# Will this change to a Trainium2 kernel pass its check?

The kernel runs 4 model parts in a row (deberta, fastc, griffin, zamba) on the 8 cores of one Trainium2 chip. It is written with Tile and Bass and kept as a source tree under src/, which a build step joins into one file. The check builds it, runs it in the instruction-level simulator with the race detector on, and compares the outputs with a reference. The source before the change passes.

## The change

~~~diff
--- a/src/common/sems.py
+++ b/src/common/sems.py
@@ -1,5 +1,5 @@
 from types import SimpleNamespace
-COUNTS = {"pe": 7, "act": 5, "dve": 7, "pool": 4}
+COUNTS = {"pe": 7, "act": 5, "dve": 8, "pool": 4}
 NORM = {"tallied": ("dve", 3), "rooted": ("pool", 0), "shifted": ("dve", 4), "centred_d": ("dve", 5), "centred_a": ("act", 3),
         "flipped": ("pe", 5), "fed_d": ("dve", 6), "fed_a": ("act", 4)}
 class Sems:
--- a/src/schedule.py
+++ b/src/schedule.py
@@ -117,46 +117,47 @@
 def zamba(g):
     z, sp = g.zamba, g.nc.sync
     g.nc.gpsimd.memset(z.raw[:, :, 0:3], 0.0)
-    with Exchange(g.tc, [*gr_sends.parts_outs(g, 0), *za_sends.enter_outs(g), *gr_sends.parts_outs(g, 1), gr_sends.y2(g, 0), *de_sends.rows_outs(g)]) as x:
+    outs = [*gr_sends.parts_outs(g, 0), *za_sends.enter_outs(g), *gr_sends.parts_outs(g, 1), gr_sends.y2(g, 0), *de_sends.rows_outs(g), gr_sends.y2(g, 1)]
+    with Exchange(g.tc, outs) as x:
         gr_mlp.wide(g, 0)
         gr_mlp.narrow(g, 0)
         gr_sends.parts(g, x, 0, 0)
         gr_mlp.wide(g, 1, za_load.Join(g, 31, range(0, 2), 1))
-        gr_mlp.narrow(g, 1, za_load.Join(g, 31, range(2, 4), 2))
         gr_mlp.add_up(g, 0)
         za_sends.features(g, x, 1)
         za_enter.squares(g, g.griffin.yt0)
         za_sends.squares(g, x, 2, z.sums)
         gr_mlp.by_rows(g, 0)
+        gr_mlp.narrow(g, 1, za_load.Join(g, 31, range(2, 4), 2))
         tables.fetch(g, ACT.Softplus)
+        za_load.finish_join(g, 31)
+        gr_sends.features(g, x, 0, 4)
         gr_sends.parts(g, x, 1, 3)
-        gr_sends.features(g, x, 0, 4)
         de_sends.rows(g, x, 5)
-    za_load.finish_join(g, 31)
-    za_load.join(g, 29)
-    stream.sent(g, 8.0)
-    za_close.residual(g)
-    stream.feed(g, 32, 33)
-    store(g, 2, slice(0, 256))
-    for i in range(2):
-        store(g, i, slice(0, 768))
-    za_enter.run(g, gr_mlp.Sum(g, 1, 3, 6, 3))
-    za_mix.run(g)
-    with Exchange(g.tc, [*za_sends.outs_outs(g), *za_sends.close_outs(g), gr_sends.y2(g, 1)]) as x:
+        stream.sent(g, 8.0)
+        za_close.residual(g)
+        stream.feed(g, 32, 33)
+        store(g, 2, slice(0, 256))
+        for i in range(2):
+            store(g, i, slice(0, 768))
+        za_enter.run(g, gr_mlp.Sum(g, 1, 3, 6, 3), za_load.Join(g, 29, range(4), 4, 6))
+        za_mix.run(g)
+        gr_mlp.by_rows(g, 1)
+        gr_sends.features(g, x, 1, 6)
+    with Exchange(g.tc, [*za_sends.outs_outs(g), *za_sends.close_outs(g)]) as x:
         za_close.project(g, 0)
         za_sends.outs(g, x, 0, 1)
         za_close.squares(g)
         za_sends.squares(g, x, 0, z.sums2)
         za_close.project(g, 1)
         za_sends.outs(g, x, 1, 2)
-        gr_mlp.by_rows(g, 1)
-        gr_sends.features(g, x, 1, 6)
         za_close.root(g)
         for n in range(3):
             za_close.finish(g, n)
             za_sends.columns(g, x, n, 3 + n)
-    store(g, 2, slice(256, 512))
-    for (q, cols, _), y in zip(za_close.PARTS, z.all_y):
+    for n, ((q, cols, _), y) in enumerate(zip(za_close.PARTS, z.all_y)):
         out = g.outs[3][q * 128 : (q + 1) * 128, :].rearrange("p (r c) -> p r c", r=8)
         sp.dma_start(out=out[:, :, cols], in_=y[:])
+        if n == 0:
+            store(g, 2, slice(256, 512))
 
--- a/src/zamba/enter.py
+++ b/src/zamba/enter.py
@@ -24,7 +24,7 @@
     dve.tensor_scalar(root, root, 1.0 / width, eps, ALU.mult, ALU.add).then_inc(added, 1)
     pool.wait_ge(added, 2)
     pool.tensor_tensor(root, root, g.c.root[:].to_broadcast([128, 2]), ALU.pow).then_inc(rooted, 1)
-def run(g, aside):
+def run(g, aside, join):
     nc, z, arena = g.nc, g.zamba, g.arena
     made, swept, spreads, timed, linked, turned = g.sem.pe[:6]
     curved, softened, faded = g.sem.act[:3]
@@ -48,7 +48,7 @@
         (faded, HEADS): [z.fade[:]],
         (turned, HEADS): [g.c.eye[:]],
         (valued, 2 * HEADS): [z.v[:], z.by[:], *arena.held(4, 5)],
-    } | aside.done()
+    } | aside.done() | join.done()
     with g.tc.tile_critical(name="za_in", done=done):
         clock.keep(g, 7, 8)
         for n in range(3):
@@ -64,6 +64,8 @@
                 sweep(g, n - 1, swept, scaled, curved)
             if n + 3 <= BLOCKS + HEADS:
                 make(g, n + 3, slots, made, scaled)
+            if 2 <= n <= 5:
+                join.chunk(n - 2)
             if n == 3:
                 steps(g, softened, stepped, timed)
             if n == 4:
--- a/src/zamba/load.py
+++ b/src/zamba/load.py
@@ -55,10 +55,11 @@
         dve.wait_ge(joined, 2)
         dve.tensor_tensor(z.w_dt[:], z.raw_dt[:, 0:K, :], z.raw_dt[:, K:, :], ALU.add).then_inc(joined, 1)
 class Join:
-    def __init__(self, g, n, chunks=range(4), first=0):
+    def __init__(self, g, n, chunks=range(4), on_act=0, on_dve=None):
         self.g, self.n, self.width, self.half = g, n, *((512, n - W_Z) if n < W_U else (U_COLS, n - W_U))
         self.chunks = chunks
-        self.scaled_b, (self.scaled_a, self.joined) = g.sem.act[first], g.sem.dve[first : first + 2]
+        first = on_act if on_dve is None else on_dve
+        self.scaled_b, (self.scaled_a, self.joined) = g.sem.act[on_act], g.sem.dve[first : first + 2]
     def chunk(self, i):
         nc, z, w, k = self.g.nc, self.g.zamba, stream.slot(self.g, self.n), self.chunks[i]
         part = lambda side: w[:, (side * 4 + k) * self.width : (side * 4 + k + 1) * self.width]
~~~

## Review

The diff moves za_enter.run, za_mix.run and the Griffin row work inside the first Exchange of zamba and gives run a join argument. In src/schedule.py around that hunk: in what order do the calls of the old zamba stand, and what runs before and after them?

~~~text
$ cat -n src/schedule.py | sed -n '95,165p'
95	    tables.fetch(g, ACT.Exp)
96	    za_load.prepare(g)
97	    gr_rows.residual(g)
98	    with Exchange(g.tc, gr_sends.mix_outs(g)) as x:
99	        gr_recur.run(g)
100	        gr_sends.mix(g, x)
101	    stream.sent(g, 1.0)
102	    stream.feed(g, 28, 28)
103	    za_load.join(g, 30)
104	    with Exchange(g.tc, gr_sends.rows_outs(g)) as x:
105	        gr_rows.run(g)
106	        gr_sends.rows(g, x)
107	    stream.sent(g, 5.0)
108	    tables.fetch(g, ACT.Gelu_apprx_tanh)
109	    stream.feed(g, 31, 31)
110	    stream.feed(g, 29, 29)
111	    za_load.join(g, 28)
112	def store(g, i, rows):
113	    y = g.y_all[i][:, :, :].rearrange("t r d -> t (r d)" if i == 2 else "r p f -> (r p) f")
114	    half = y.shape[1] // 2
115	    for cols in (slice(0, half), slice(half, 2 * half)):
116	        g.nc.sync.dma_start(out=g.outs[i][rows, cols], in_=y[rows, cols])
117	def zamba(g):
118	    z, sp = g.zamba, g.nc.sync
119	    g.nc.gpsimd.memset(z.raw[:, :, 0:3], 0.0)
120	    with Exchange(g.tc, [*gr_sends.parts_outs(g, 0), *za_sends.enter_outs(g), *gr_sends.parts_outs(g, 1), gr_sends.y2(g, 0), *de_sends.rows_outs(g)]) as x:
121	        gr_mlp.wide(g, 0)
122	        gr_mlp.narrow(g, 0)
123	        gr_sends.parts(g, x, 0, 0)
124	        gr_mlp.wide(g, 1, za_load.Join(g, 31, range(0, 2), 1))
125	        gr_mlp.narrow(g, 1, za_load.Join(g, 31, range(2, 4), 2))
126	        gr_mlp.add_up(g, 0)
127	        za_sends.features(g, x, 1)
128	        za_enter.squares(g, g.griffin.yt0)
129	        za_sends.squares(g, x, 2, z.sums)
130	        gr_mlp.by_rows(g, 0)
131	        tables.fetch(g, ACT.Softplus)
132	        gr_sends.parts(g, x, 1, 3)
133	        gr_sends.features(g, x, 0, 4)
134	        de_sends.rows(g, x, 5)
135	    za_load.finish_join(g, 31)
136	    za_load.join(g, 29)
137	    stream.sent(g, 8.0)
138	    za_close.residual(g)
139	    stream.feed(g, 32, 33)
140	    store(g, 2, slice(0, 256))
141	    for i in range(2):
142	        store(g, i, slice(0, 768))
143	    za_enter.run(g, gr_mlp.Sum(g, 1, 3, 6, 3))
144	    za_mix.run(g)
145	    with Exchange(g.tc, [*za_sends.outs_outs(g), *za_sends.close_outs(g), gr_sends.y2(g, 1)]) as x:
146	        za_close.project(g, 0)
147	        za_sends.outs(g, x, 0, 1)
148	        za_close.squares(g)
149	        za_sends.squares(g, x, 0, z.sums2)
150	        za_close.project(g, 1)
151	        za_sends.outs(g, x, 1, 2)
152	        gr_mlp.by_rows(g, 1)
153	        gr_sends.features(g, x, 1, 6)
154	        za_close.root(g)
155	        for n in range(3):
156	            za_close.finish(g, n)
157	            za_sends.columns(g, x, n, 3 + n)
158	    store(g, 2, slice(256, 512))
159	    for (q, cols, _), y in zip(za_close.PARTS, z.all_y):
160	        out = g.outs[3][q * 128 : (q + 1) * 128, :].rearrange("p (r c) -> p r c", r=8)
161	        sp.dma_start(out=out[:, :, cols], in_=y[:])
~~~

Lines 135 to 144 of src/schedule.py show run and mix after the first Exchange and join 29 ahead of run. The changed hunk of the diff calls join.chunk inside za_enter.run, so src/zamba/enter.py is read: which semaphores do the swept, made and scaled steps use, and which engine order surrounds iterations 2 to 5?

~~~text
$ cat -n src/zamba/enter.py | sed -n '1,80p'
1	from concourse import mybir
2	from src.common import clock, stream
3	from src.zamba import links
4	from src.zamba.config import BLOCKS, EPS, GET, HEADS, IN, K, PUT, T, TAPS
5	from src.zamba.plan import U_COLS, W_U, W_Z
6	ACT, ALU, AXIS = mybir.ActivationFunctionType, mybir.AluOpType, mybir.AxisListType
7	ORDER = (PUT, GET, 0, 1, 2, 3)
8	def squares(g, yt):
9	    nc, z, bank = g.nc, g.zamba, g.arena.bank(4)[:, 0:2]
10	    squared, summed, filed = g.sem.act[0], g.sem.pe[0], g.sem.dve[0]
11	    done = {(squared, 1): [yt[:]], (summed, 1): [z.sq[:], z.ones[:]], (filed, 1): [z.sums[:], *g.arena.held(4)]}
12	    with g.tc.tile_critical(name="za_squares", done=done):
13	        nc.scalar.activation(z.sq[:], yt[:], ACT.Square).then_inc(squared, 1)
14	        nc.tensor.wait_ge(squared, 1)
15	        for q in range(2):
16	            last = nc.tensor.matmul(bank[:, q : q + 1], lhsT=z.sq[:, q * 128 : (q + 1) * 128], rhs=z.ones[:, 0:1], start=True, stop=True)
17	        last.then_inc(summed, 1)
18	        nc.vector.wait_ge(summed, 1)
19	        nc.vector.tensor_copy(z.sums[:], bank).then_inc(filed, 1)
20	def root_of(g, sums, root, width, eps, added, rooted):
21	    dve, pool = g.nc.vector, g.nc.gpsimd
22	    dve.tensor_reduce(root, sums.rearrange("p r q -> p q r"), AXIS.X, ALU.add).then_inc(added, 1)
23	    dve.wait_ge(added, 1)
24	    dve.tensor_scalar(root, root, 1.0 / width, eps, ALU.mult, ALU.add).then_inc(added, 1)
25	    pool.wait_ge(added, 2)
26	    pool.tensor_tensor(root, root, g.c.root[:].to_broadcast([128, 2]), ALU.pow).then_inc(rooted, 1)
27	def run(g, aside):
28	    nc, z, arena = g.nc, g.zamba, g.arena
29	    made, swept, spreads, timed, linked, turned = g.sem.pe[:6]
30	    curved, softened, faded = g.sem.act[:3]
31	    added, scaled, stepped, masked, gapped, valued = g.sem.dve[:6]
32	    rooted = g.sem.pool[0]
33	    slots = [stream.slot(g, n) for n in (W_U, W_U + 1, W_Z, W_Z + 1)]
34	    done = {
35	        (made, 1 + BLOCKS + HEADS): [z.h[:], z.w_dt[:], *(s[:] for s in slots)],
36	        (swept, BLOCKS): [z.raw[:], z.taps[:]],
37	        (spreads, 3): [z.ones[:], g.c.ones[:], z.sel[:], z.dt[:]],
38	        (curved, BLOCKS + 1): [z.u[:], z.gate[:]],
39	        (softened, 1): [z.rate[:]],
40	        (added, 5): [z.all_sums[:], z.root[:], z.diag[:]],
41	        (rooted, 1): [g.c.root[:]],
42	        (scaled, 1 + BLOCKS + HEADS): [z.scale[:], z.gate[:], *arena.held(0)],
43	        (timed, 1): [g.c.eye32[:]],
44	        (stepped, 3): [z.step[:], z.one[:]],
45	        (linked, 1): [],
46	        (masked, 3): [z.link[:], z.tri[:], *arena.held(2)],
47	        (gapped, 2 * HEADS): arena.held(6, 7),
48	        (faded, HEADS): [z.fade[:]],
49	        (turned, HEADS): [g.c.eye[:]],
50	        (valued, 2 * HEADS): [z.v[:], z.by[:], *arena.held(4, 5)],
51	    } | aside.done()
52	    with g.tc.tile_critical(name="za_in", done=done):
53	        clock.keep(g, 7, 8)
54	        for n in range(3):
55	            make(g, n, slots, made, scaled)
56	        scales(g, added, rooted, spreads)
57	        make(g, 3, slots, made, scaled)
58	        take(g, 0, made, scaled)
59	        nc.scalar.wait_ge(scaled, 1)
60	        nc.scalar.activation(z.dt[:, 0, :], z.dt[:, 0, :], ACT.Softplus, bias=z.rate[:, 0:1]).then_inc(softened, 1)
61	        for n in range(1, 1 + BLOCKS + HEADS):
62	            take(g, n, made, scaled)
63	            if n <= BLOCKS:
64	                sweep(g, n - 1, swept, scaled, curved)
65	            if n + 3 <= BLOCKS + HEADS:
66	                make(g, n + 3, slots, made, scaled)
67	            if n == 3:
68	                steps(g, softened, stepped, timed)
69	            if n == 4:
70	                links.links(g, curved, linked)
71	            if n == 6:
72	                by_position(g, timed, stepped)
73	                links.spread(g, stepped, spreads)
74	            if n == 7:
75	                links.mask(g, linked, masked)
76	            if n >= 8:
77	                links.gaps(g, n - 8, spreads, gapped)
78	                links.fade(g, n - 8, gapped, faded)
79	            if n >= 9:
80	                links.values(g, n - 9, curved, turned, valued)
~~~

Lines 135 to 144 of src/schedule.py also call finish_join and join for weights 31 and 29. The Join class of the diff lives in src/zamba/load.py: what does chunk write and wait on, what does done return, and does the old join do work that the new Join leaves out?

~~~text
$ cat -n src/zamba/load.py | sed -n '1,80p'
1	import concourse.bass as bass
2	import numpy as np
3	from concourse import mybir
4	from src.common import stream, vectors
5	from src.common.arena import P
6	from src.common.stream import rows
7	from src.zamba.config import BLOCKS, GET, HEADS, K, PUT, TAPS, V
8	from src.zamba.plan import G_A, G_O, NCOLS, TAP, U_COLS, W_U, W_Z
9	ACT, ALU = mybir.ActivationFunctionType, mybir.AluOpType
10	def run(g):
11	    z, pid = g.zamba, g.c.pid
12	    w = lambda n: g.ins["zamba_" + n]
13	    items = [(z.rows[at : at + k, :], w(n)[:].rearrange("(k p) -> k p", p=P)) for at, n, k in ((G_A, "g_a", 2 * K), (G_O, "g_o", HEADS))]
14	    val = w("taps")[:, bass.ds(pid * 512, 512)].rearrange("j (b p) -> b j p", p=P)
15	    items += [(z.rows[TAP + 4 * b : TAP + 4 * b + TAPS, :], val[b]) for b in range(HEADS)]
16	    for e, b in enumerate((PUT, GET)):
17	        items += [(z.rows[TAP + 4 * b : TAP + 4 * b + TAPS, :], w("taps")[:, bass.ds(pid // 4 * P + (V + 256 * e), P)])]
18	    items += [(z.skip[:], w("skip")[:].unsqueeze(0).partition_broadcast(P))]
19	    items += [(z.head[:, i : i + 1], w(n)[:].unsqueeze(1)) for i, n in enumerate(("dt_bias", "a_log"))]
20	    items += [(z.tri[:], g.nc.inline_tensor(np.triu(np.ones((P, P), np.float32)), name="tri_c")[:, :])]
21	    items += [(z.raw_dt[:], rows(w("w_dt"), 0, 2 * K))]
22	    stream.bring(g, "za_small", g.sem.small[3], g.nc.sync, items)
23	def prepare(g):
24	    nc, z = g.nc, g.zamba
25	    dve, act = nc.vector, nc.scalar
26	    turned, raised = g.sem.pe[0], g.sem.act[0]
27	    listed, tapped, rated, joined = g.sem.dve[:4]
28	    cleared = g.sem.pool[0]
29	    done = {
30	        (turned, 1): [z.rows[:], g.c.eye[:]],
31	        (listed, 1): [z.cols[:], *g.arena.held(6)],
32	        (raised, 1): [],
33	        (tapped, BLOCKS * TAPS): [z.taps[:]],
34	        (rated, 3): [z.rate[:], z.head[:], z.sel[:], g.c.eye32[:]],
35	        (joined, 3): [z.raw_dt[:], z.w_dt[:], z.cols[:]],
36	        (cleared, 2): [z.ones[:], z.one[:]],
37	    }
38	    with g.tc.tile_critical(name="za_prepare", done=done):
39	        for t in (z.ones, z.one):
40	            nc.gpsimd.memset(t[:], 1.0).then_inc(cleared, 1)
41	        vectors.turn(g, z.rows, z.cols, NCOLS, 6, (turned, 1), listed)
42	        act.activation(z.rate[:, 1:2], z.head[:, 1:2], ACT.Exp).then_inc(raised, 1)
43	        dve.tensor_copy(z.rate[:, 0:1], z.head[:, 0:1]).then_inc(rated, 1)
44	        dve.tensor_copy(z.sel[:], g.c.eye32[0:HEADS, 0:HEADS].unsqueeze(2).to_broadcast([HEADS, HEADS, P])).then_inc(rated, 1)
45	        dve.wait_ge(raised, 1)
46	        dve.tensor_scalar(z.rate[:, 1:2], z.rate[:, 1:2], -1.0, None, ALU.mult).then_inc(rated, 1)
47	        dve.wait_ge(listed, 1)
48	        for b in range(BLOCKS):
49	            for j in range(TAPS):
50	                at = TAP + 4 * b + j
51	                dve.tensor_scalar(z.taps[:, b, j, :], g.c.eye[:], z.cols[:, at : at + 1], None, ALU.mult).then_inc(tapped, 1)
52	        for i in range(2):
53	            gain = z.cols[:, G_A + i * K : G_A + (i + 1) * K].unsqueeze(2).to_broadcast([P, K, HEADS])
54	            dve.tensor_tensor(z.raw_dt[:, i * K : (i + 1) * K, :], z.raw_dt[:, i * K : (i + 1) * K, :], gain, ALU.mult).then_inc(joined, 1)
55	        dve.wait_ge(joined, 2)
56	        dve.tensor_tensor(z.w_dt[:], z.raw_dt[:, 0:K, :], z.raw_dt[:, K:, :], ALU.add).then_inc(joined, 1)
57	class Join:
58	    def __init__(self, g, n, chunks=range(4), first=0):
59	        self.g, self.n, self.width, self.half = g, n, *((512, n - W_Z) if n < W_U else (U_COLS, n - W_U))
60	        self.chunks = chunks
61	        self.scaled_b, (self.scaled_a, self.joined) = g.sem.act[first], g.sem.dve[first : first + 2]
62	    def chunk(self, i):
63	        nc, z, w, k = self.g.nc, self.g.zamba, stream.slot(self.g, self.n), self.chunks[i]
64	        part = lambda side: w[:, (side * 4 + k) * self.width : (side * 4 + k + 1) * self.width]
65	        gain = lambda side: z.cols[:, G_A + side * K + 4 * self.half + k : G_A + side * K + 4 * self.half + k + 1]
66	        nc.scalar.activation(part(1), part(1), ACT.Copy, scale=gain(1)).then_inc(self.scaled_b, 1)
67	        nc.vector.tensor_scalar(part(0), part(0), gain(0), None, ALU.mult).then_inc(self.scaled_a, 1)
68	        nc.vector.wait_ge(self.scaled_a, i + 1)
69	        nc.vector.wait_ge(self.scaled_b, i + 1)
70	        nc.vector.tensor_tensor(part(0), part(0), part(1), ALU.add).then_inc(self.joined, 1)
71	    def done(self):
72	        count = len(self.chunks)
73	        return {(self.scaled_a, count): [], (self.scaled_b, count): [], (self.joined, count): [stream.slot(self.g, self.n)[:], self.g.zamba.cols[:]]}
74	def join(g, n):
75	    j = Join(g, n)
76	    with g.tc.tile_critical(name=f"za_join{n}", done=j.done()):
77	        for i in range(4):
78	            j.chunk(i)
79	    if n >= W_U:
80	        finish_join(g, n)
~~~

Chunk at lines 62 to 70 of src/zamba/load.py scales and adds in slot n, and run takes pe 0 to 5, act 0 to 2, dve 0 to 5, pool 0; line 80 calls finish_join for n at or above W_U. Line 66 of src/zamba/enter.py calls make: which make reads slot 29, and does it wait for joined?

~~~text
$ cat -n src/zamba/enter.py | sed -n '80,158p'
80	                links.values(g, n - 9, curved, turned, valued)
81	        nc.tensor.wait_ge(masked, 3)
82	        aside.add()
83	        links.gaps(g, HEADS - 1, spreads, gapped)
84	        links.fade(g, HEADS - 1, gapped, faded)
85	        for h in range(HEADS):
86	            links.weigh_values(g, h, turned, valued)
87	            if h >= 2:
88	                continue
89	            links.values(g, h + 2, curved, turned, valued)
90	        nc.scalar.wait_ge(scaled, 1 + BLOCKS + HEADS)
91	        nc.scalar.activation(z.gate[:], z.gate[:], ACT.Silu).then_inc(curved, 1)
92	        aside.file()
93	def bank_of(g, n):
94	    return g.arena.bank((n - 1) % 3)[:, 0:T] if n else g.arena.bank(3)[0:HEADS, 0:T]
95	def make(g, n, slots, made, scaled):
96	    pe, z = g.nc.tensor, g.zamba
97	    if n >= 4:
98	        pe.wait_ge(scaled, n - 2)
99	    for k in range(K):
100	        if n == 0:
101	            w = z.w_dt[:, k, :]
102	        elif n <= BLOCKS:
103	            at = k % 4 * U_COLS + ORDER[n - 1] * 128
104	            w = slots[k // 4][:, at : at + 128]
105	        else:
106	            at = k % 4 * 512 + (n - 1 - BLOCKS) * 128
107	            w = slots[2 + k // 4][:, at : at + 128]
108	        last = pe.matmul(bank_of(g, n), lhsT=w, rhs=z.h[:, k, :], start=k == 0, stop=k == K - 1)
109	    last.then_inc(made, 1)
110	def take(g, n, made, scaled):
111	    dve, z = g.nc.vector, g.zamba
112	    scale = z.scale[:] if n else z.scale[0:HEADS, :]
113	    if n == 0:
114	        out = z.dt[:, 0, :]
115	    elif n <= BLOCKS:
116	        out = z.raw[:, ORDER[n - 1], 3:]
117	    else:
118	        out = z.gate[:, n - 1 - BLOCKS, :]
119	    dve.wait_ge(made, n + 1)
120	    dve.tensor_tensor(out, bank_of(g, n), scale, ALU.mult).then_inc(scaled, 1)
121	def scales(g, added, rooted, spreads):
122	    nc, z, bank = g.nc, g.zamba, g.arena.bank(6)[:, 0:T]
123	    root_of(g, z.all_sums[:], z.root[:], IN, EPS, added, rooted)
124	    nc.vector.wait_ge(rooted, 1)
125	    for q in range(2):
126	        nc.vector.tensor_scalar(z.diag[:, q, :], g.c.eye32[:], z.root[:, q : q + 1], None, ALU.mult).then_inc(added, 1)
127	    nc.tensor.wait_ge(added, 4)
128	    for q in range(2):
129	        last = nc.tensor.matmul(bank[:, q * 128 : (q + 1) * 128], lhsT=z.ones[:], rhs=z.diag[:, q, :], start=True, stop=True)
130	    last.then_inc(spreads, 1)
131	    nc.vector.wait_ge(spreads, 1)
132	    nc.vector.tensor_copy(z.scale[:], bank).then_inc(added, 1)
133	    nc.vector.wait_ge(added, 5)
134	def sweep(g, n, swept, scaled, curved):
135	    nc, z, b = g.nc, g.zamba, ORDER[n]
136	    out = g.arena.bank(4 + n % 2)[:, 0:T]
137	    nc.tensor.wait_ge(scaled, n + 2)
138	    if n >= 2:
139	        nc.tensor.wait_ge(curved, n - 1)
140	    for j in range(TAPS):
141	        last = nc.tensor.matmul(out, lhsT=z.taps[:, b, j, :], rhs=z.raw[:, b, j : j + T], start=j == 0, stop=j == TAPS - 1)
142	    last.then_inc(swept, 1)
143	    nc.scalar.wait_ge(swept, n + 1)
144	    nc.scalar.activation(z.u[:, b, :], out, ACT.Silu).then_inc(curved, 1)
145	def steps(g, softened, stepped, timed):
146	    nc, z, bank = g.nc, g.zamba, g.arena.bank(7)
147	    nc.vector.wait_ge(softened, 1)
148	    nc.vector.tensor_scalar(z.step[:], z.dt[:, 0, :], z.rate[:, 1:2], None, ALU.mult).then_inc(stepped, 1)
149	    nc.vector.wait_ge(stepped, 1)
150	    nc.vector.tensor_tensor_scan(z.dt[:, 1, :], z.one[:], z.step[:], 0.0, ALU.mult, ALU.add).then_inc(stepped, 1)
151	    nc.tensor.wait_ge(stepped, 2)
152	    for i in range(2):
153	        for q in range(2):
154	            at = (i * 2 + q) * HEADS
155	            last = nc.tensor.transpose(bank[:, at : at + HEADS], z.dt[:, i, q * 128 : (q + 1) * 128], g.c.eye32[0:HEADS, 0:HEADS])
156	    last.then_inc(timed, 1)
157	def by_position(g, timed, stepped):
158	    dve, z = g.nc.vector, g.zamba
~~~

The new run takes act index 4 and dve indices 6 and 7 for the join, beside Sum(g, 1, 3, 6, 3) from line 143 of src/schedule.py. Which lines in src define W_U, W_Z and Sum?

~~~text
$ grep -rnE 'W_U\b|W_Z\b|class |COUNTS|NORM\b|Sum\(|Join\(|sem\.(pe|act|dve|pool)\[[^]]*[3-9]|tile_critical' src
src/griffin/recur.py:5:from src.griffin.plan import W_U
src/griffin/recur.py:13:    bent, raised, rooted = g.sem.act[:3]
src/griffin/recur.py:14:    capped, squared, opened, fed, run_, mixed = g.sem.dve[:6]
src/griffin/recur.py:28:    with g.tc.tile_critical(name="gr_recur", done=done):
src/griffin/recur.py:48:                    stream.free(g, W_U + k, last)
src/griffin/mlp.py:16:    with g.tc.tile_critical(name=f"gr_wide{h}", done=done):
src/griffin/mlp.py:47:    with g.tc.tile_critical(name=f"gr_narrow{h}", done=done):
src/griffin/mlp.py:70:class Sum:
src/griffin/mlp.py:88:    s = Sum(g, h)
src/griffin/mlp.py:89:    with g.tc.tile_critical(name=f"gr_sum{h}", done=s.done()):
src/griffin/mlp.py:98:    with g.tc.tile_critical(name=f"gr_by_rows{h}", done=done):
src/griffin/rows.py:13:    squared, halved, copied, filed = g.sem.act[:4]
src/griffin/rows.py:14:    added, scaled, kept, gained = g.sem.dve[:4]
src/griffin/rows.py:34:    with g.tc.tile_critical(name="gr_rows", done=done):
src/griffin/plan.py:8:W_U, W_Y, W_GATE, W_O, W_MLP, W_DOWN = 19, 21, 23, 24, 26, 27
src/griffin/plan.py:78:    for first, n in ((W_U, "u"), (W_Y, "y")):
src/griffin/enter.py:7:from src.griffin.plan import G_A, W_U, W_Y
src/griffin/enter.py:23:    with g.tc.tile_critical(name="gr_scale", done=done):
src/griffin/enter.py:51:    w = [stream.slot(g, n + h) for n in (W_U, W_Y) for h in range(2)]
src/griffin/enter.py:62:    with g.tc.tile_critical(name="gr_in", done=done):
src/griffin/enter.py:82:    with g.tc.tile_critical(name="gr_split", done=done):
src/griffin/load.py:5:from src.griffin.plan import B_I, B_R, G_A, G_M, NCOLS, RATE, RATE0, TAIL_COLS, W_GATE, W_U
src/griffin/load.py:36:    with g.tc.tile_critical(name="gr_prepare", done=done):
src/griffin/load.py:49:class Aside:
src/griffin/load.py:53:        self.w = [stream.slot(g, W_U + half) for half in range(2)]
src/griffin/load.py:72:    dve, r, packed, w = g.nc.vector, g.griffin, g.sem.dve[3], stream.slot(g, W_GATE)
src/griffin/load.py:73:    with g.tc.tile_critical(name="gr_pack", done={(packed, 4): [r.w_gate[:], r.w_gate_tail[:], w[:]]}):
src/deberta/mix.py:27:    with g.tc.tile_critical(name="de_mix", done=done):
src/deberta/project.py:13:    laid_d, queried, listed, packed_d = g.sem.dve[:4]
src/deberta/project.py:28:    with g.tc.tile_critical(name="de_project", done=done):
src/deberta/ffn.py:26:    with g.tc.tile_critical(name="de_ffn", done=done):
src/deberta/attend.py:11:    valued, scored, turned, mixed = g.sem.pe[:4]
src/deberta/attend.py:12:    raised, moved, stored = g.sem.act[:3]
src/deberta/attend.py:13:    peaked, inverted, kept, filed, closed = g.sem.dve[:5]
src/deberta/attend.py:30:    with g.tc.tile_critical(name="de_attend", done=done):
src/schedule.py:124:        gr_mlp.wide(g, 1, za_load.Join(g, 31, range(0, 2), 1))
src/schedule.py:125:        gr_mlp.narrow(g, 1, za_load.Join(g, 31, range(2, 4), 2))
src/schedule.py:143:    za_enter.run(g, gr_mlp.Sum(g, 1, 3, 6, 3))
src/common/arena.py:10:class Arena:
src/common/stream.py:29:    sp, issued = g.nc.sync, g.sem.pool[3]
(89 lines in all)
~~~

Line 107 of src/zamba/enter.py reads slots[2 + k // 4] from n = 1 + BLOCKS on; make waits at line 98 on scaled and nowhere in lines 95 to 109 on joined. The grep stopped at 40 lines and left W_Z unshown. From line 70 of src/griffin/mlp.py: which semaphores does Sum(g, 1, 3, 6, 3) take beside the join?

~~~text
$ cat -n src/griffin/mlp.py | sed -n '8,87p'
8	    nc, r, arena = g.nc, g.griffin, g.arena
9	    made, bent, met = g.sem.pe[0], g.sem.act[0], g.sem.dve[0]
10	    w, hid = stream.slot(g, W_MLP), (r.hid0, r.hid1)[h]
11	    done = {
12	        (made, 2 * KF): [*(t[:] for t in r.normed), w[:], *([g.c.ones[:], *arena.held(6)] if h == 0 else [])],
13	        (bent, KF): [],
14	        (met, KF): [hid[:], r.act[:], *arena.held(0, 2), *(arena.held(4, 5) if h == 0 else [])],
15	    } | (aside.done() if aside else {})
16	    with g.tc.tile_critical(name=f"gr_wide{h}", done=done):
17	        if h == 0:
18	            clock.keep(g, 6, 7)
19	            for piece in range(len(ROW_PIECES)):
20	                for f in range(KF):
21	                    widen(g, h, f, [piece], made)
22	        for f in range(KF):
23	            if h:
24	                if f >= 2:
25	                    nc.tensor.wait_ge(met, f - 1)
26	                widen(g, h, f, range(len(ROW_PIECES)), made)
27	            nc.scalar.wait_ge(made, 2 * f + 1)
28	            if f >= 2:
29	                nc.scalar.wait_ge(met, f - 1)
30	            nc.scalar.activation(r.act[:, f % 2, :], sum_of(g, h, f, 0), ACT.Gelu_apprx_tanh).then_inc(bent, 1)
31	            nc.vector.wait_ge(made, 2 * f + 2)
32	            nc.vector.wait_ge(bent, f + 1)
33	            nc.vector.tensor_tensor(hid[:, f, :], r.act[:, f % 2, :], sum_of(g, h, f, 1), ALU.mult).then_inc(met, 1)
34	            if aside and f:
35	                aside.chunk(f - 1)
36	def sum_of(g, h, f, i):
37	    return g.arena.bank((f if h == 0 else f % 2) * 2 + i)[:, 0:HALF]
38	def narrow(g, h, aside=None):
39	    nc, r, arena = g.nc, g.griffin, g.arena
40	    summed, moved, kept = g.sem.pe[1], g.sem.act[1], g.sem.dve[1]
41	    w, hid, part = stream.slot(g, W_DOWN), *((r.hid0, r.part0), (r.hid1, r.part1))[h]
42	    done = {
43	        (summed, KD): [hid[:], w[:]],
44	        (moved, KD // 2): [part[:], *arena.held(4, 6)],
45	        (kept, KD // 2): [part[:], *arena.held(5, 7)],
46	    } | (aside.done() if aside else {})
47	    with g.tc.tile_critical(name=f"gr_narrow{h}", done=done):
48	        for j in range(KD):
49	            out = arena.bank(4 + j % 4)[:, 0:HALF]
50	            engine, copy, sem = (nc.vector, nc.vector.tensor_copy, kept) if j % 2 else (nc.scalar, nc.scalar.copy, moved)
51	            if j >= 4:
52	                nc.tensor.wait_ge(sem, (j - 4) // 2 + 1)
53	            for f in range(KF):
54	                last = nc.tensor.matmul(out, lhsT=w[:, f * D + j * 128 : f * D + j * 128 + 128], rhs=hid[:, f, :], start=f == 0, stop=f == KF - 1)
55	            last.then_inc(summed, 1)
56	            engine.wait_ge(summed, j + 1)
57	            copy(part[:, j, :], out).then_inc(sem, 1)
58	        for i in range(len(aside.chunks) if aside else 0):
59	            aside.chunk(i)
60	def widen(g, h, f, pieces, made):
61	    pe, r, w = g.nc.tensor, g.griffin, stream.slot(g, W_MLP)
62	    for i in range(2):
63	        for piece in pieces:
64	            for k in ROW_PIECES[piece]:
65	                at, place = (i * KD + k) * 384 + f * 128, (k - ROW_PIECES[piece][0]) * OWN
66	                rows = r.normed[piece][:, 4 * h : 4 * h + 4, place : place + OWN]
67	                last = pe.matmul(sum_of(g, h, f, i), lhsT=w[:, at : at + 128], rhs=rows, start=k == 0, stop=k == KD - 1)
68	        if pieces[-1] == len(ROW_PIECES) - 1:
69	            last.then_inc(made, 1)
70	class Sum:
71	    def __init__(self, g, h, bank=0, on_pe=0, on_act=0):
72	        r = g.griffin
73	        self.g, self.h, self.bank, self.summed, self.filed = g, h, bank, g.sem.pe[on_pe], g.sem.act[on_act]
74	        self.parts, self.yt = ((r.parts0, r.yt0), (r.parts1, r.yt1))[h]
75	        self.total = g.arena.bank(bank)[:, 0:HALF]
76	    def add(self):
77	        pe, eye = self.g.nc.tensor, self.g.c.eye[:]
78	        pe.matmul(self.total, lhsT=eye, rhs=self.g.griffin.xts[:, 4 * self.h : 4 * self.h + 4, :], start=True, stop=False)
79	        for c in range(8):
80	            last = pe.matmul(self.total, lhsT=eye, rhs=self.parts[:, c, :], start=False, stop=c == 7)
81	        last.then_inc(self.summed, 1)
82	    def file(self):
83	        self.g.nc.scalar.wait_ge(self.summed, 1)
84	        self.g.nc.scalar.copy(self.yt[:], self.total).then_inc(self.filed, 1)
85	    def done(self):
86	        return {(self.summed, 1): [self.parts[:], self.g.griffin.xts[:], self.g.c.eye[:]], (self.filed, 1): [self.yt[:], *self.g.arena.held(self.bank)]}
87	def add_up(g, h):
~~~

From the same grep, W_Z stayed unshown, as did BLOCKS, HEADS and K from the import at src/zamba/enter.py line 4. Which numbers do they hold, and so which value of n at line 105 is the first that reads slot 29, and where do Sems and Exchange of the diff stand?

~~~text
$ grep -rnE '^[A-Z_, ]*\b(W_Z|BLOCKS|HEADS|PUT|K)\b.* = |^class |^PARTS' src
src/griffin/mlp.py:70:class Sum:
src/griffin/load.py:49:class Aside:
src/deberta/config.py:1:T, D, HEADS, E, F = 768, 768, 12, 64, 3072
src/deberta/project.py:7:Q, K, V = range(3)
src/common/arena.py:10:class Arena:
src/common/consts.py:14:class Consts:
src/common/exchange.py:2:class Exchange:
src/common/sems.py:5:class Sems:
src/build.py:43:class Module:
src/fastc/config.py:1:T, D, HEADS, E, F = 768, 512, 8, 64, 2048
src/fastc/project.py:9:Q, K, V = range(3)
src/zamba/config.py:1:T, D, V, HEADS = 256, 2048, 4096, 4
src/zamba/config.py:3:K = IN // 128
src/zamba/config.py:4:BLOCKS = HEADS + 2
src/zamba/config.py:5:PUT, GET = HEADS, HEADS + 1
src/zamba/close.py:48:PARTS = ((0, slice(0, COLS), 0), (1, slice(0, COLS // 2), 2), (1, slice(COLS // 2, COLS), 4))
src/zamba/plan.py:8:W_Z, W_U, W_O = 28, 30, 32
src/zamba/load.py:57:class Join:
~~~

Sum takes bank 3, pe 6 and act 3, apart from join's act 4 and dve 6, 7. W_Z 28, W_U 30, BLOCKS 6: slots[3] is slot 29, first read by make 7 at n = 4, which waits scaled 5, while chunk(2) and chunk(3) are issued later. How does Exchange in src/common/exchange.py treat its outs?

~~~text
$ cat -n src/common/exchange.py | sed -n '1,70p'
1	GROUP = [list(range(8))]
2	class Exchange:
3	    def __init__(self, tc, outs):
4	        self.outs, self.context = outs, tc.collective(replica_groups=GROUP, shared_outs=list(outs), sems=len(outs))
5	    def __enter__(self):
6	        self.cc = self.context.__enter__()
7	        return self
8	    def __exit__(self, *error):
9	        return self.context.__exit__(*error)
10	    def scatter(self, i, src, pattern, view=None):
11	        self._send(i, src, view, rearrange=pattern)
12	    def gather(self, i, src, pattern, view=None):
13	        self._send(i, src, view, repeat=pattern)
14	    def _send(self, i, src, view, **pattern):
15	        out = self.outs[i] if view is None else view
16	        inc = self.cc.remote_dma_broadcast_einops(out, src, remote_sem=self.cc.sems[i], **pattern)
17	        self.cc.wait_inc(self.cc.sems[i], inc, acquire=[self.outs[i]])
~~~

The moved lines call stream.feed for 32 and 33 and stream.sent inside the Exchange, with slot 29 now joined after that feed. src/common/stream.py holds both: which slot do tensors 29, 32 and 33 take, and what does feed wait on?

~~~text
$ cat -n src/common/stream.py | sed -n '1,75p'
1	from types import SimpleNamespace
2	from src.common.arena import BF16, P, WEIGHTS, recut
3	UNIT = 2048
4	TURNS = 8
5	PLACES = (
6	    (0, 2, ()), (2, 3, ()), (5, 3, ()), (8, 3, ()), (11, 3, ()), (14, 3, ()),
7	    (17, 3, ()), (20, 3, ()), (23, 2, ()), (25, 2, ()), (0, 2, (0,)), (2, 2, (1,)),
8	    (4, 3, (1, 2)), (7, 3, (2, 3)), (10, 1, (3,)), (11, 2, (4,)), (13, 2, (4, 5)), (15, 2, (5,)),
9	    (17, 2, (6,)), (19, 3, (6, 7)), (22, 3, (7, 8)), (0, 3, (10, 11)), (3, 3, (11, 12)), (25, 2, (9,)),
10	    (6, 3, (12, 13)), (9, 3, (13, 14, 15)), (12, 3, (15, 16)), (15, 2, (17,)), (17, 2, (18,)), (19, 2, (19,)),
11	    (21, 4, (19, 20)), (0, 4, (21, 22)), (4, 2, (22,)), (25, 2, (23,)),
12	)
13	def ring(nc, tc, arena):
14	    put = lambda n, first, units: arena.put(f"load{n}", [P, units * UNIT], BF16, WEIGHTS[0] + first * UNIT * 2)
15	    return SimpleNamespace(
16	        slots=[put(n, first, units) for n, (first, units, _) in enumerate(PLACES)],
17	        landed=[tc.alloc_semaphore(f"landed{i}") for i in range(TURNS)],
18	        freed=[tc.alloc_semaphore(f"freed{i}") for i in range(TURNS)],
19	        calm=tc.alloc_semaphore("calm"),
20	    )
21	def slot(g, n):
22	    return g.ring.slots[n]
23	def feed(g, first, last, calm=0):
24	    for n in range(first, last + 1):
25	        load(g, n, g.loads[n], calm)
26	def free(g, n, reader):
27	    reader.then_inc(g.ring.freed[n % TURNS], 1)
28	def sent(g, us):
29	    sp, issued = g.nc.sync, g.sem.pool[3]
30	    with g.tc.tile_critical(name="sent", done={(issued, 1): []}):
31	        g.nc.gpsimd.nop().then_inc(issued, 1)
32	        sp.wait_ge(issued, 1)
33	        sp.nop(cycle_cnt=int(us * 1200))
34	def arrived(g, first):
35	    first.then_inc(g.ring.calm, 1)
36	def load(g, n, pieces, calm):
37	    sp, tensor = g.nc.sync, slot(g, n)
38	    landed = g.ring.landed[n % TURNS]
39	    with g.tc.tile_critical(name=f"load{n}", done={(landed, 16 * len(pieces)): [tensor[:]]}):
40	        if calm:
41	            sp.wait_ge(g.ring.calm, calm)
42	        for m in PLACES[n][2]:
43	            sp.wait_ge(g.ring.freed[m % TURNS], m // TURNS + 1)
44	        for first, view, *rest in pieces:
45	            lane, step = rest or (0, view.shape[-1])
46	            out = tensor[lane : lane + view.shape[0], first : first + 1]
47	            runs = [[step, view.shape[1]]] if len(view.shape) == 3 else []
48	            sp.dma_start(out=recut(out, [out.ap[0], *runs, [1, view.shape[-1]]]), in_=view).then_inc(landed, 16)
49	def rows(w, lo, hi):
50	    return w[lo * P : hi * P, :].rearrange("(k p) n -> p k n", p=P)
51	def cols(w, at, n):
52	    return w[:, at : at + n].rearrange("(k p) n -> p k n", p=P)
53	def rows_inner(w):
54	    return w[:, :].rearrange("(p k) n -> p k n", p=P)
55	def bring(g, name, sem, queue, items):
56	    done = {(sem, 16 * len(items)): list({out.tensor.name: g.arena.whole(out) for out, _ in items}.values())}
57	    with g.tc.tile_critical(name=name, done=done):
58	        for out, view in items:
59	            queue.dma_start(out=out, in_=view).then_inc(sem, 16)
~~~

The moved calls bear on when peers' data arrive: gr_sends.parts 1 now stands after features 0, and y2 1 joins the first Exchange. Which lines in src/griffin/sends.py name the sends, their outs and their tiles?

~~~text
$ grep -rnE . src/griffin/sends.py
1:from src.griffin.config import MAIN, Q, TAIL_AT
2:BLOCK = slice(0, MAIN)
3:def channels(g):
4:    r = g.griffin
5:    return [r.u_own[BLOCK, :, :], r.tail_u[TAIL_AT, :, :], r.side_own[BLOCK, :, :], r.tail_side[TAIL_AT, :, :]]
6:def u_outs(g):
7:    return [*(t[:] for t in g.griffin.us), *channels(g)]
8:def u_pieces(g, x):
9:    for piece, u in enumerate(g.griffin.uc):
10:        x.gather(piece, u[:].rearrange("p k t -> p (k t)"), "R p f -> S p R f")
11:def u_channels(g, x):
12:    r = g.griffin
13:    for n, src in enumerate((r.u_block, r.u_tail, r.side_block, r.side_tail)):
14:        out = channels(g)[n].rearrange_multi_partition("(q k) r t -> q k r t", q=Q)
15:        x.scatter(3 + n, src[:].rearrange_multi_partition("(s q) k t -> s q k t", s=8), "R S q k t -> S q k R t", out)
16:def mix_outs(g):
17:    return [g.griffin.mixr[:], g.griffin.tail_mixr[:]]
18:def mix(g, x):
19:    r = g.griffin
20:    for i, (src, out) in enumerate(((r.mix[BLOCK, :], r.mixr), (r.tail_mix[TAIL_AT, :], r.tail_mixr))):
21:        view = out[:].rearrange_multi_partition("(r q) k a -> r q k a", r=8)
22:        x.scatter(i, src.rearrange_multi_partition("(q k) (s a) -> q k s a", q=Q, s=8), "R q k S a -> S R q k a", view)
23:def rows_outs(g):
24:    return [*(t[:] for t in g.griffin.normed), g.griffin.xts[:]]
25:def rows(g, x):
26:    r = g.griffin
27:    for piece, t in enumerate(r.ht):
28:        x.gather(piece, t[:].rearrange("p k t -> p (k t)"), "R p f -> S p R f")
29:    x.scatter(len(r.ht), r.xt[:], "R p S a -> S p R a")
30:def parts_outs(g, h):
31:    return [(g.griffin.parts0, g.griffin.parts1)[h][:]]
32:def parts(g, x, h, i):
33:    x.scatter(i, (g.griffin.part0, g.griffin.part1)[h][:], "R p S t -> S p R t")
34:def y2(g, h):
35:    return g.y_all[2][:, :, :].rearrange("(h q p) r d -> h p q r d", h=2, p=128)[h]
36:def features(g, x, h, i):
37:    x.gather(i, (g.griffin.y0, g.griffin.y1)[h][:], "R p q d -> S p q R d")
~~~

Places 29, 32, 33 start at units 19, 4, 25 with 2 each, so they are apart; with calm 0, as for 32 and 33, the waits written in load are on freed counts. Lines 3 to 17 of exchange.py hand the ordering to tc.collective. Which lines in lib/concourse define collective and tile_critical?

~~~text
$ grep -rnE 'def (collective|tile_critical|wait_inc)|class .*(Collective|Critical)|shared_outs|in_collective' lib/concourse
(library or docs, not printed)
~~~

The grep pointed to lib/concourse/tile.py line 603 for TileCollectiveContext and line 727 for wait_inc; it did not show what a block waits for at exit. From line 603 of that file: may critical blocks, DMAs and reads of the outs stand inside an open collective, as the change puts run, mix and the stores there?

~~~text
$ cat -n lib/concourse/tile.py | sed -n '603,682p'
(library or docs, not printed)
~~~

Lines 603 to 682 of lib/concourse/tile.py say that data readiness is declared with acquire= or acquire_for_writing= of wait_inc; they do not fully settle the move of run, mix and the stores of lines 140 to 142. The question for the check: does slot 29, read by make at n = 7 with no wait on joined, end in a data race?

## Verdict

1. The change drops the separate za_join29 block and puts Join 29 inside za_in; it also moves run, mix and the stores of lines 140 to 142 into the first Exchange.
2. Before, join(g, 29) was a tile_critical of its own (src/zamba/load.py:74-78); its done entry (line 73) released slot 29 to za_in.
3. Now chunk(0) to chunk(3) are issued at n = 2, 3, 4, 5. W_Z is 28, so slot 29 is slots[3]. BLOCKS is 6, so make with n = 7 is the first to read it (src/zamba/enter.py:106-107). It is issued at loop n = 4 (line 66), ahead of chunk(2).
4. Its wait is scaled >= 5 (line 98), met by take 0 to 4. On the vector engine chunk(0) and chunk(1) stand before take 4, but chunk(2) follows take 4 and chunk(3) follows take 5. Both write part(0) in place (load.py:67, 70), columns that make 7 reads. Nothing in make waits on joined, so the tensor engine's read is unordered with those writes: the race should fire.
5. Semaphores: join has act 4 and dve 6, 7; run stops at act 2, dve 5; Sum has pe 6, act 3 (mlp.py:71-73). COUNTS dve 8 suffices.
6. Slots: places 29, 32, 33 are units 19-20, 4-5, 25-26 (stream.py:5-12).
7. A deadlock from the longer Exchange is not closed by the lines read; it remains open and weighs less.

Forecast: data race.

## The check

~~~text
tile_stack_deberta_fastc_griffin_zamba.py: 48 modules, 2625 lines
E   concourse.bass_interp.WorkerRaceCondition: Worker process crashed during simulation: 1 (exit code 1), 2 (exit code 1), 3 (exit code 1), 4 (exit code 1), 5 (exit code 1), 6 (exit code 1), 7 (exit code 1), 8 (exit code 1)
E   Worker 1 raised bass_rust.RaceCondition: Single-core race (core 0)
E   READ(timed_kernel/load29_123) without proper synchronization with prior op WRITE(timed_kernel/load29_123) which is DVE instruction #387, but this READ is only synchronized with DVE instructions through #386.
E   Prior Instruction I-3913 : DVE TensorScalarPtr out=[dt.bfloat16@timed_kernel/load29_123_set+1024:[[4096, 128], [1, 512]]] in=[dt.bfloat16@timed_kernel/load29_123_set+1024:[[4096, 128], [1, 512]], dt.float32@timed_kernel/za_cols_253_set+6:[[44, 128], [1, 1]]] op0=AluOpType.mult reverse0=False op1=AluOpType.bypass reverse1=False apply_transpose=False is_tensor_scalar_addr=False is_scalar_tensor_tensor=False is_tensor_tensor_scan=False negate_second_output=False  update:S[dve6]++1 layer=timed_kernel
E   Current Instruction I-3910 :  PE Matmult out=[dt.float32@pair0_set:[[1024, 128], [1, 256]]] in=[dt.bfloat16@timed_kernel/za_h_290_set+1536:[[2048, 128], [1, 256]], dt.bfloat16@timed_kernel/load29_123_set+1024:[[4096, 128], [1, 128]]] start_tensor_calc=False stop_tensor_calc=False tile_size=(128, 128) tile_position=(0, 0)  layer=timed_kernel
E   Prior WRITE AP: PhysicalAccessPattern(ap=[[4096, 128], [1, 512]], offset=1024, dtype=dt.bfloat16, dynamic_ap_info=None, memref='timed_kernel/load29_123', memsetref='timed_kernel/load29_123_set', shape_register=None, bass_ap=None)
E   Current READ AP: PhysicalAccessPattern(ap=[[4096, 128], [1, 128]], offset=1024, dtype=dt.bfloat16, dynamic_ap_info=None, memref='timed_kernel/load29_123', memsetref='timed_kernel/load29_123_set', shape_register=None, bass_ap=None)
E   Shadow view of prior WRITE:2587
E   Shadow view of current READ:2597
E   Prior Instruction Traceback:
E     File "test_sim_stack_deberta_fastc_griffin_zamba.py", line 1161, in test_tile_stack_deberta_fastc_griffin_zamba
E       _rtest()
E     File "test_sim_stack_deberta_fastc_griffin_zamba.py", line 867, in test_tile_stack_deberta_fastc_griffin_zamba
E       _ret = tile_stack_deberta_fastc_griffin_zamba_kernel(tc, ins, outs)
E     File "src/main.py:26, in tile_stack_deberta_fastc_griffin_zamba_kernel
E       schedule__run(g)
E     File "src/schedule.py:40, in schedule__run
E       schedule__zamba(g)
E     File "src/schedule.py:143, in schedule__zamba
E       zamba_enter__run(g, griffin_mlp__Sum(g, 1, 3, 6, 3), zamba_load__Join(g, 29, range(4), 4, 6))
E     File "src/zamba/enter.py:68, in zamba_enter__run
E       join.chunk(n - 2)
E     File "src/zamba/load.py:68, in chunk
E       nc.vector.tensor_scalar(part(0), part(0), gain(0), None, zamba_load__ALU.mult).then_inc(self.scaled_a, 1)
E   Current Instruction Traceback:
E     File "test_sim_stack_deberta_fastc_griffin_zamba.py", line 1161, in test_tile_stack_deberta_fastc_griffin_zamba
E       _rtest()
E     File "test_sim_stack_deberta_fastc_griffin_zamba.py", line 867, in test_tile_stack_deberta_fastc_griffin_zamba
E       _ret = tile_stack_deberta_fastc_griffin_zamba_kernel(tc, ins, outs)
E     File "src/main.py:26, in tile_stack_deberta_fastc_griffin_zamba_kernel
E       schedule__run(g)
E     File "src/schedule.py:40, in schedule__run
E       schedule__zamba(g)
E     File "src/schedule.py:143, in schedule__zamba
E       zamba_enter__run(g, griffin_mlp__Sum(g, 1, 3, 6, 3), zamba_load__Join(g, 29, range(4), 4, 6))
E     File "src/zamba/enter.py:66, in zamba_enter__run
E       zamba_enter__make(g, n + 3, slots, made, scaled)
E     File "src/zamba/enter.py:110, in zamba_enter__make
E       last = pe.matmul(zamba_enter__bank_of(g, n), lhsT=w, rhs=z.h[:, k, :], start=k == 0, stop=k == zamba_config__K - 1)
E   caused by RuntimeError: in instruction I-3910: OpDebugInfo(OpDebugInfoData { op_name: None, tensorizer_id: None, filename: Some("tile_stack_deberta_fastc_griffin_zamba.py"), lineno: Some(2154), bass_funcname: Some("zamba_enter__make"), kernel_name: Some("test_tile_stack_deberta_fastc_griffin_zamba:timed_kernel"), 
E   (The other workers' errors are in this exception's `raised`, and on stderr.)
1 failed
~~~

## Finding the cause

The race detector names the write of chunk(2) in load29, DVE, dve6, and the read of make at the call in src/zamba/enter.py line 66, so slot 29 is the hazard. Lines 60 to 74 of the changed file: what stands before and after the call of join.chunk in the loop of run?

~~~text
$ cat -n src/zamba/enter.py | sed -n '52,84p'
52	    with g.tc.tile_critical(name="za_in", done=done):
53	        clock.keep(g, 7, 8)
54	        for n in range(3):
55	            make(g, n, slots, made, scaled)
56	        scales(g, added, rooted, spreads)
57	        make(g, 3, slots, made, scaled)
58	        take(g, 0, made, scaled)
59	        nc.scalar.wait_ge(scaled, 1)
60	        nc.scalar.activation(z.dt[:, 0, :], z.dt[:, 0, :], ACT.Softplus, bias=z.rate[:, 0:1]).then_inc(softened, 1)
61	        for n in range(1, 1 + BLOCKS + HEADS):
62	            take(g, n, made, scaled)
63	            if n <= BLOCKS:
64	                sweep(g, n - 1, swept, scaled, curved)
65	            if n + 3 <= BLOCKS + HEADS:
66	                make(g, n + 3, slots, made, scaled)
67	            if 2 <= n <= 5:
68	                join.chunk(n - 2)
69	            if n == 3:
70	                steps(g, softened, stepped, timed)
71	            if n == 4:
72	                links.links(g, curved, linked)
73	            if n == 6:
74	                by_position(g, timed, stepped)
75	                links.spread(g, stepped, spreads)
76	            if n == 7:
77	                links.mask(g, linked, masked)
78	            if n >= 8:
79	                links.gaps(g, n - 8, spreads, gapped)
80	                links.fade(g, n - 8, gapped, faded)
81	            if n >= 9:
82	                links.values(g, n - 9, curved, turned, valued)
83	        nc.tensor.wait_ge(masked, 3)
84	        aside.add()
~~~

Line 66 of src/zamba/enter.py stands before line 67, so make 7 at n = 4 is issued ahead of chunk(2) and chunk(3), and no wait on joined follows. A wait alone would block: sweep(4) at n = 5 stands behind make 7 on the tensor engine. Does an earlier start of the chunks with one wait on joined cure the race?

The race detector names a write by chunk(2) to load29 on DVE (src/zamba/load.py:68) and a read by the matmul of make, called at src/zamba/enter.py:66, that is ordered only up to the DVE instruction before it. The new lines 67 and 68 run chunk(0) to chunk(3) at n = 2 to 5, while make 7, the first reader of slots[3], is issued at n = 4 and waits only for scaled 5, the increment of take 4. chunk(2) follows take 4 and chunk(3) follows take 5. The old join(g, 29) was a block of its own ahead of za_in and gave that order. A wait for joined 4 alone would deadlock, as chunk(3) on ACT would stand behind the Silu of sweep(4), whose matmuls follow make 7.

~~~diff
--- a/src/zamba/enter.py
+++ b/src/zamba/enter.py
@@ -62,10 +62,12 @@
             take(g, n, made, scaled)
             if n <= BLOCKS:
                 sweep(g, n - 1, swept, scaled, curved)
+            if n <= 4:
+                join.chunk(n - 1)
+            if n == 4:
+                nc.tensor.wait_ge(join.joined, 4)
             if n + 3 <= BLOCKS + HEADS:
                 make(g, n + 3, slots, made, scaled)
-            if 2 <= n <= 5:
-                join.chunk(n - 2)
             if n == 3:
                 steps(g, softened, stepped, timed)
             if n == 4:
~~~

The race on load29 should be gone: the four chunks are issued at n = 1 to 4 and the tensor engine waits for joined 4 before make 7. No cycle is expected, since sweep(3) stands ahead of that wait. The check likely passes; the longer Exchange is the remaining doubt.

~~~text
tile_stack_deberta_fastc_griffin_zamba.py: 48 modules, 2627 lines
Relative error of output 0 in the simulator: 3.128e-03
Relative error of output 1 in the simulator: 4.646e-03
Relative error of output 2 in the simulator: 7.547e-03
Relative error of output 3 in the simulator: 8.779e-03
1 passed
~~~

The fix was run again with one part left out at a time (lines of the changed kernel):
- src/zamba/enter.py:65: needed; without it: E   concourse._compat.FailWithoutRetryException: tile_critical(done=...) section critical_3759_za_in (traced at src/zamba/enter.py:52): no instruction of the body reads or writes timed_kernel/za_cols_
- src/zamba/enter.py:67: needed; without it: E   AssertionError: tile_critical(done=...) (traced at src/zamba/enter.py:52): the body adds 8 to Sem119 (dve6), but done= lists 4

## Why

In src/zamba/enter.py the changed loop issued make 7, the first reader of slot 29, at n = 4, before chunk(2) and chunk(3). Its wait, scaled >= 5, is met by take 4, which chunk(2) follows on DVE. The first run ended in a RaceCondition on load29: a PE Matmult from make against the DVE scaling of chunk(2). The patch issued the chunks at n = 1 to 4 and put a PE wait for joined 4 before make 7; that run passed. The two leave-out runs stopped on the done list of za_in, so they do not isolate the earlier chunks from the wait. The read of slot 29 held with its join in a block before za_in, or inside za_in behind a wait for all four chunks, and raced there behind a wait that counted only takes.

Read before the verdict: src/schedule.py:95-165, src/zamba/enter.py:1-80, src/zamba/load.py:1-80, src/zamba/enter.py:80-158, src/griffin/mlp.py:8-87, src/common/exchange.py:1-70, src/common/stream.py:1-75, lib/concourse/tile.py:603-682.
